# Will this change to a Trainium2 kernel pass its check?

The kernel runs 3 model parts in a row (dino, conformer, roberta) on the 8 cores of one Trainium2 chip. It is written with Tile and Bass and kept as a source tree under src/, which a build step joins into one file. The check builds it, runs it in the instruction-level simulator with the race detector on, and compares the outputs with a reference. The source before the change passes.

## The change

~~~diff
--- a/src/roberta/attention.py
+++ b/src/roberta/attention.py
@@ -1,7 +1,8 @@
 from src.common.matmul import Columns, add_bias, add_rows, copy
 from src.common.names import ACTF, ALU, BF16, P, spread_inner
-from src.common.softmax import divide, minus_max
+from src.common.softmax import divide
 from src.roberta.config import DH, DL, H, KD, KO, T, VP, col, half
+from src.roberta.guard import Guard
 from src.roberta.start import swapped
 from src.roberta.traffic import send
 class Attention:
@@ -9,7 +10,8 @@
         self.k, self.nc, self.layer = k, k.nc, layer
         self.qT, self.kT = (k.areas["acts"].tile([P, 4, T], BF16, n) for n in ("qT", "kT"))
         self.v = k.v_tiles[layer % 2]
-        self.ps, self.sums, self.mT, self.pT, self.mix, self.mixT = {}, {}, {}, {}, {}, {}
+        self.guard = Guard(k, self.qT, self.kT)
+        self.ps, self.sums, self.pT, self.mix, self.mixT = {}, {}, {}, {}, {}
     def v_mm(self, X, kks=range(KD)):
         k, w = self.k, self.k.w[self.layer, "w_v"]
         if kks[0] == 0:
@@ -52,47 +54,21 @@
             both = spread_inner(k.bias(bias, self.layer, 2 * g, 2), P)
             self.nc.vector.tensor_tensor(out=dst[:, cs, half(X)], in0=ps[:], in1=both, op=ALU.add)
         k.release(ps)
-    def scores(self, X, g):
-        k = self.k
-        s = self.ps["s", X, g] = k.bank([P, 2, 2, T], n=2)
-        for pair in range(2):
-            for par in range(2):
-                rows = slice(64 * par, 64 * (par + 1))
-                c = 2 * g + pair
-                k.mm(s[:, par, pair, :], self.qT[rows, c, half(X)], self.kT[rows, c, :], True, True)
-    def row_max(self, X, g):
-        s, m = self.ps["s", X, g], self.k.negm_tiles[2 * X + g]
-        minus_max(self.nc, m[:, 0:4], s[:].rearrange("p a b r -> p (a b) r"))
-        self.k.release(s)
-    def max_T(self, X, g):
-        k = self.k
-        ps = self.ps["mT", X, g] = k.bank([P, P], BF16)
-        for par in range(2):
-            k.transpose(ps[64 * par : 64 * (par + 1), :], k.negm_tiles[2 * X + g][:, 0:64])
-    def max_T_evac(self, X, g, on_act):
-        k, ps = self.k, self.ps["mT", X, g]
-        t = self.mT[X, g] = k.areas["small"].tile([P, P], BF16, "mT")
-        copy(self.nc, t[:], ps[:], on_act)
-        k.release(ps)
     def probs_mm(self, X, g):
         k = self.k
         st = self.ps["st", X, g] = k.bank([P, 2, 2, 2, P], n=2)
         for pair in range(2):
             c = 2 * g + pair
-            for par in range(2):
-                rows = slice(64 * par, 64 * (par + 1))
-                shift = self.mT[X, g][rows, :].unsqueeze(1).to_broadcast([64, 2, P])
-                k.mm(st[:, par, pair, :, :], k.sel[rows, 2 * par + pair, :], shift, True, False)
             for kc in range(2):
                 for par in range(2):
                     rows = slice(64 * par, 64 * (par + 1))
                     keys, queries = self.kT[rows, c, half(kc)], self.qT[rows, c, half(X)]
-                    k.mm(st[:, par, pair, kc, :], keys, queries, False, kc == 1)
+                    k.mm(st[:, par, pair, kc, :], keys, queries, True, True)
     def probs_exp(self, X, g):
         k, st = self.k, self.ps["st", X, g]
         p = self.pT[X, g] = k.areas["probs"].tile([P, 2, 2, 2, P], BF16, "pT")
         flat = lambda t: t[:].rearrange("p a b c q -> p (a b c q)")
-        self.nc.scalar.activation(out=flat(p), in_=flat(st), func=ACTF.Exp, scale=0.125)
+        self.nc.scalar.activation(out=flat(p), in_=flat(st), func=ACTF.Exp, scale=self.guard.scale[X][:])
         k.release(st)
     def values(self, X, g):
         k = self.k
@@ -107,7 +83,9 @@
         mix = self.mix[X, g] = k.areas["small"].tile([P, 256], BF16, "mix")
         rec = k.areas["small"].tile([P, 4], ps.dtype, "rec")
         self.nc.vector.reciprocal(rec[:], ps[:, :, DH])
-        divide(self.nc, mix[:].rearrange("p (h e) -> p h e", h=4), ps[:, :, 0:DH], rec[:])
+        by_head = mix[:].rearrange("p (h e) -> p h e", h=4)
+        divide(self.nc, by_head, ps[:, :, 0:DH], rec[:], self.guard.safe[X][:])
+        self.nc.vector.tensor_tensor(out=by_head, in0=by_head, in1=self.guard.outputs(X, g), op=ALU.add)
         k.release(ps)
     def mix_T(self, X, g):
         k = self.k
--- /dev/null
+++ b/src/roberta/guard.py
@@ -0,0 +1,85 @@
+import concourse.bass as bass
+from src.common.matmul import accumulate, turn_tiles
+from src.common.names import ALU, AXIS, BF16, F32, I32, P
+from src.common.softmax import RowSoftmax
+from src.roberta.config import DH, H, KF, T, half
+SAFE_SCORE = 60.0
+SCALE = 0.125
+SAFE_NORM = SAFE_SCORE / SCALE
+KEYS, QUERIES = range(2)
+def place(k):
+    nc, keep = k.nc, k.areas["keep"]
+    k.head_rows = keep.tile([P, 2], BF16, "head_rows")
+    nc.vector.memset(k.head_rows[:], 0.0)
+    for par in range(2):
+        nc.vector.memset(k.head_rows[DH * par : DH * (par + 1), par : par + 1], 1.0)
+    k.exact = keep.tile([P, 2 * H, DH], BF16, "exact")
+class Guard:
+    def __init__(self, k, qT, kT):
+        self.k, self.nc, self.sources = k, k.nc, (kT, qT)
+        k.nc.gpsimd.memset(k.exact[:], 0.0)
+        small = lambda name, X, dtype=F32, rows=P: k.areas["small"].tile([rows, 1], dtype, f"{name}{X}")
+        self.top, self.scale, self.safe = ([small(name, X) for X in range(2)] for name in ("top", "scale", "safe"))
+        self.too_large = [small("too_large", X, BF16) for X in range(2)]
+        self.unsafe = [small("unsafe", X, I32, 1) for X in range(2)]
+        self.squares, self.bank = {}, None
+    def square(self, what, X):
+        proof = int((what, X) == (QUERIES, 1))
+        if proof not in self.squares:
+            tile = self.k.areas["acts"].tile([P, KF, T], BF16, "hT")
+            self.squares[proof] = tile[:, 0:8, :].rearrange("p (w c) t -> p w c t", w=2)
+        x, to = self.sources[what][:, :, half(X)], self.squares[proof][:, what, :, half(X)]
+        self.nc.vector.tensor_tensor(out=to, in0=x, in1=x, op=ALU.mult)
+    def norms(self, what, X):
+        if self.bank is None:
+            self.bank, self.n = self.k.bank([P, 512]), 0
+        squares = self.squares[int((what, X) == (QUERIES, 1))]
+        for c in range(4):
+            out = self.bank[:, self.n : self.n + 2]
+            self.n += 2
+            self.k.mm(out, squares[:, what, c, half(X)], self.k.head_rows[:], True, True)
+    def find(self, X):
+        self.nc.vector.reduce_max(out=self.top[X][:], in_=self.bank[:, 0 : self.n], axis=AXIS.X)
+        others = self.top[0][:] if X else 0.0
+        self.nc.vector.tensor_scalar(self.too_large[X][:], self.top[X][:], others, SAFE_NORM, ALU.max, ALU.is_gt)
+    def gather(self, X):
+        self.k.mm(self.bank[:, 64:65], self.k.consts.ones[:], self.too_large[X][:], True, True)
+    def decide(self, X):
+        found, tensor_scalar = self.bank[:, 64:65], self.nc.vector.tensor_scalar
+        tensor_scalar(self.scale[X][:], found, 0.5, SCALE, ALU.is_le, ALU.mult)
+        tensor_scalar(self.unsafe[X][:], found[0:1], 0.5, None, ALU.is_gt)
+        tensor_scalar(self.safe[X][:], found, 0.5, None, ALU.is_le)
+        self.k.release(self.bank)
+        self.bank = None
+    def exact(self, X, v):
+        k, nc, tc = self.k, self.nc, self.k.tc
+        flag = nc.values_load(self.unsafe[X][:], min_val=0, max_val=1)
+        order = list(k.banks.free)
+        with tc.If(flag > 0):
+            heads = k.areas["acts"].tile([P, KF, T], BF16, "hT")
+            keys, queries = (heads[0:DH, H * i : H * (i + 1), :] for i in range(2))
+            for to, source in ((keys, self.sources[KEYS]), (queries, self.sources[QUERIES])):
+                for par in range(2):
+                    nc.vector.tensor_copy(to[:, par::2, :], source[DH * par : DH * (par + 1), :, :])
+            s, turned, out = k.bank([P, T]), k.bank([P, 2, P], BF16), k.bank([P, DH])
+            both = k.areas["small"].tile([P, 2, T], BF16, "x_prob", bufs=1)
+            prob, probT = both[:, 0, :], both[:, 1, :].rearrange("p (a b) -> p a b", a=2)
+            with tc.For_i(0, H) as h:
+                of_head = lambda x: x[:, bass.ds(h, 1), :].rearrange("p o t -> p (o t)")
+                nc.tensor.matmul(s[:], of_head(queries)[:, half(X)], of_head(keys), start=True, stop=True)
+                soft = RowSoftmax(nc, k.areas["small"], s[:], scale=SCALE)
+                soft.find_max()
+                soft.exp(prob)
+                turn_tiles(nc, lambda kc: turned[:, kc, :], lambda kc: prob[:, half(kc)], k.consts.ident[:], range(2))
+                nc.vector.tensor_copy(probT, turned[:])
+                v_of = lambda kc: v[:, kc, bass.ds(h, 1), 0:DH].rearrange("p o e -> p (o e)")
+                accumulate(nc, out[:], lambda kc: probT[:, kc, :], v_of, range(2))
+                soft.invert()
+                to = k.exact[:].rearrange("p (h x) e -> p h x e", x=2)[:, bass.ds(h, 1), X, :]
+                nc.vector.tensor_scalar_mul(to.rearrange("p o e -> p (o e)"), out[:], soft.inverse[:])
+            for t in (s, turned, out):
+                k.release(t)
+        k.banks.free = order
+    def outputs(self, X, g):
+        return self.k.exact[:].rearrange("p (h x) e -> p h x e", x=2)[:, 4 * g : 4 * g + 4, X, :]
+
--- a/src/roberta/plan.py
+++ b/src/roberta/plan.py
@@ -6,9 +6,9 @@
 from src.roberta.config import D, H, KD, NL, T, VP
 AREAS = (
     Area("x_in", 4),
-    Area("keep", 50),
+    Area("keep", 51),
     Area("raw", 8),
-    Area("small", 9, whole=True, bufs=2),
+    Area("small", 10, whole=True, bufs=2),
     Area("acts", 12),
     Area("probs", 4, bufs=2),
     Area("z", 4, bufs=2),
@@ -42,11 +42,9 @@
         keep = self.areas["keep"]
         self.x_T, self.y_T = (keep.tile([P, KD, T], BF16, n) for n in ("x_T", "y_T"))
         self.v_tiles = [keep.tile([P, 2, H, VP], BF16, f"v{i}") for i in range(2)]
-        self.negm_tiles = [keep.tile([P, 64], BF16, f"negm{i}") for i in range(4)]
         self.recv = [keep.tile([P, D], BF16, f"recv{i}") for i in range(4)]
         for X in range(2):
             self.u[0, X] = self.u[1, X] = keep.tile([P, D], BF16, f"u{X}")
-        self.sel = keep.tile([P, 4, P], BF16, "sel")
     def bias(self, name, layer, c, n=1):
         return self.vec(name, layer * self.vec.block_of(name).count(name) // NL + c, n)
     def affine(self, site, layer, kk):
--- a/src/roberta/stages.py
+++ b/src/roberta/stages.py
@@ -6,22 +6,22 @@
 from src.roberta.traffic import open_block
 FIRST = """
     TA0 cA0@a kA0 TA1 cA1@a qA0 kA1 TA2 cA2@a qA1 kA2 TA3 cA3@a columns qA2 kA3 qA3 KeA0@a KeA1@a QeA0 QeA1
-    VA0 VA1 TB0 cB0 TB1 cB1@a TB2 cB2 TB3 cB3@a VA2 VA3 VeA@a kB0 kB1 kB2 kB3 KeB0@a KeB1@a qB0 qB1 qB2 qB3
-    QeB1 QeB0 VB0 VB1 SA1 MA1 SA0 MA0 VB2 VB3 mTA1 mcA1@a VeB@a STA1 PA1 SB0 mTA0 mcA0 STA0 PA0 MB0
-    PVA1 DA1 mTB0 mcB0 PVA0 xTA1 xcA1@a DA0 STB0 xTA0 xcA0@a PB0 rsA SB1 RA1 OA10 OA11 uA1@a RA0 OA0 OA1 uA0@a
-    MB1 mTB1 mcB1 PVB0 DB0 STB1 PB1 xTB0 xcB0@a rsB RB1 PVB1 DB1 aA1
-    norm_columns xTB1 xcB1@a OB10 OB11 gelu uB1@a RB0 OB0 OB1 uB0@a aA0 w16@v gA nA0 z3@A1 z3@A0 tA0 nA1 tA1 eA4@a tA2 eA0 eA6
+    VA0 VA1 TB0 cB0 TB1 cB1@a TB2 cB2 TB3 cB3@a skA VA2 VA3 VeA@a kB0 kB1 kB2 kB3 nkA KeB0@a KeB1@a qB0 qB1 qB2 qB3
+    QeB1 QeB0 skB VB0 nkB VB1 sqA nqA fiA VB2 gaA deA sqB VB3 VeB@a STA0 PA0 STA1 PA1 rsA RA0 RA1 nqB fiB gaB deB exA
+    PVA0 DA0 STB0 PB0 PVA1 DA1 xTA0 xcA0 STB1 PB1 xTA1 xcA1 OA10 OA11 uA1@a OA0 OA1 uA0@a exB
+    rsB RB1 RB0 PVB0 DB0 PVB1 DB1 xTB0 xcB0@a xTB1 xcB1@a aA1
+    norm_columns OB10 OB11 gelu uB1@a OB0 OB1 uB0@a aA0 w16@v gA nA0 z3@A1 z3@A0 tA0 nA1 tA1 eA4@a tA2 eA0 eA6
     eA1 eA7 eA2 eA3 upA eA5@a yA0 yA1 yA2 geA4 geA5 geA6 geA0 geA1 geA7 yA3 geA12 geA8 geA9 geA2 geA3 geA13
     geA10 geA14 geA15 geA11
 """
 ATTENTION = """
     fuB1 VA0 QA2 QA0 KA2 VA1 KA0 VA2 QA1 KA1 QA3 QeA0@a faB0 faB1 {after_B} fgB@p fnB0 ftB0 fnB1 VA3 ftB1 feB4@a
-    KA3 ftB2 frB@p feB5@a KeA1@a feB0 feB1 VB0 feB2 feB3 feB6 feB7 KB2 KB3 VeA KB0 KB1 QeA1 KeB1 VB1 SA1 KeA0@a
-    KeB0@a MA1 SA0 MA0 VB2 RA0 QB0 QB1 QeB0@a VB3 VeB@a mTA1 mTA0 mcA0 mcA1@a SB0 MB0 STA0 PA0 STA1 PA1 QB2 mTB0
-    mcB0 PVA0 DA0 QB3 QeB1@a PVA1 DA1 xTA0 xcA0@a STB0 PB0 SB1 xTA1 xcA1 OA0 RA1 OA1 uA0@a OA10 OA11 uA1@a MB1
-    mTB1 mcB1 PVB0 DB0 STB1 PB1 RB1 xTB0 xcB0@a z1 PVB1 DB1 aA0 {after_A} z1 xTB1 xcB1@a RB0 aA1 gA@p nA0 nA1
-    OB10 OB11 gelu uB1@a OB0 OB1 {warm} tA0 tA1 tA2 eA0 uB0 eA1 eA6 eA2 eA7 eA4@a eA5@a eA3 upA yA0 geA0 geA1 geA2 geA3
-    yA1 geA4 yA2 geA8 geA9 geA5 geA10 yA3 geA11 geA6 geA7 geA12 geA13 geA14 geA15
+    KA3 ftB2 frB@p feB5@a KeA1@a feB0 feB1 VB0 feB2 feB3 feB6 feB7 KB2 KB3 VeA KB0 KB1 QeA1 KeB1 KeA0@a KeB0@a
+    VB1 skA sqA nkA nqA VB2 skB nkB fiA VB3 gaA deA VeB@a STA0 PA0 STA1 PA1 RA0 RA1 exA
+    PVA0 DA0 QB0 PVA1 DA1 QB1 QeB0@a xTA0 xcA0 QB2 xTA1 xcA1 QB3 QeB1@a OA0 OA1 uA0@a sqB nqB OA10 OA11 uA1@a
+    fiB gaB deB STB0 PB0 STB1 PB1 RB1 RB0 exB PVB0 DB0 z1 PVB1 DB1 aA0 {after_A} z1 xTB0 xcB0@a xTB1 xcB1@a
+    aA1 gA@p nA0 nA1 OB10 OB11 gelu uB1@a OB0 OB1 {warm} tA0 tA1 tA2 eA0 uB0 eA1 eA6 eA2 eA7 eA4@a eA5@a eA3 upA
+    yA0 geA0 geA1 geA2 geA3 yA1 geA4 yA2 geA8 geA9 geA5 geA10 yA3 geA11 geA6 geA7 geA12 geA13 geA14 geA15
 """
 def ffn(k, steps, layer, store):
     if layer == 0:
--- a/src/roberta/start.py
+++ b/src/roberta/start.py
@@ -1,6 +1,7 @@
 import concourse.bass as bass
 from src.common.matmul import copy
-from src.common.names import ALU, BF16, P, spread_inner
+from src.common.names import ALU, BF16, P
+from src.roberta import guard
 from src.roberta.config import D, DH, VP, feat, half
 def prepare(k):
     nc = k.nc
@@ -8,11 +9,7 @@
     k.load_rows()
     for t in k.v_tiles:
         nc.vector.memset(t[:, :, :, DH:VP], 1.0)
-    for t in k.negm_tiles:
-        nc.vector.memset(t[:], 0.0)
-    for par in range(2):
-        rows = slice(64 * par, 64 * (par + 1))
-        nc.vector.tensor_copy(k.sel[rows, :, :], spread_inner(k.consts.ident[rows, 64 * par : 64 * par + 4], P))
+    guard.place(k)
 def turn_input(k, X, g):
     ps = k.x_ps[X, g] = k.bank([P, 2, P], BF16)
     for j in range(2):
--- a/src/roberta/steps.py
+++ b/src/roberta/steps.py
@@ -4,6 +4,7 @@
 from src.common.stream import BRISK
 from src.roberta.attention import Attention
 from src.roberta.ffn import Ffn
+from src.roberta.guard import KEYS, QUERIES
 from src.roberta.norm import Norm
 from src.roberta.start import make_columns, read_input, start_residual, turn_input
 class Steps:
@@ -54,10 +55,14 @@
             "Q": lambda: att.qk_mm("w_q", X, n),
             "Ke": lambda: att.qk_evac("w_k", X, n, on_act),
             "Qe": lambda: att.qk_evac("w_q", X, n, on_act),
-            "S": lambda: att.scores(X, n),
-            "M": lambda: att.row_max(X, n),
-            "mT": lambda: att.max_T(X, n),
-            "mc": lambda: att.max_T_evac(X, n, on_act),
+            "sk": lambda: att.guard.square(KEYS, X),
+            "sq": lambda: att.guard.square(QUERIES, X),
+            "nk": lambda: att.guard.norms(KEYS, X),
+            "nq": lambda: att.guard.norms(QUERIES, X),
+            "fi": lambda: att.guard.find(X),
+            "ga": lambda: att.guard.gather(X),
+            "de": lambda: att.guard.decide(X),
+            "ex": lambda: att.guard.exact(X, att.v),
             "ST": lambda: att.probs_mm(X, n),
             "P": lambda: att.probs_exp(X, n),
             "PV": lambda: att.values(X, n),
~~~

## Review

The diff changes which tiles are taken from the areas keep, small and acts, and adds a Guard with a branch on a loaded flag. How are the areas of src/roberta/plan.py sized and ordered, and what lies in keep?

~~~text
$ cat -n src/roberta/plan.py | sed -n '1,75p'
1	from src.common.arena import Area
2	from src.common.names import BF16, F32, P
3	from src.common.program import Layer
4	from src.common.stream import weight
5	from src.common.vectors import ColumnBlocks, PoolVectors
6	from src.roberta.config import D, H, KD, NL, T, VP
7	AREAS = (
8	    Area("x_in", 4),
9	    Area("keep", 50),
10	    Area("raw", 8),
11	    Area("small", 9, whole=True, bufs=2),
12	    Area("acts", 12),
13	    Area("probs", 4, bufs=2),
14	    Area("z", 4, bufs=2),
15	    Area("zn", 4, bufs=2),
16	    Area("residuals", 6, bufs=3),
17	)
18	WEIGHTS = {
19	    "w_k": (2, 16, True), "w_q": (2, 16, True), "w_v": (2, 4, True),
20	    "w_o": (1, 4, False), "w_up": (1, 32, False), "w_down": (1, 4, False),
21	}
22	VECTOR_BLOCKS = ((("b_q", "b_k", "b_v", "b_up"), P), (("g_a", "b_a"), P), (("g_m", "b_m"), 2 * P))
23	PLACES = ((64, 0), (96, 32))
24	class Roberta(Layer):
25	    def __init__(self, prog, ins, out):
26	        super().__init__(prog, "roberta", AREAS, ins, out)
27	        self.x_in = self.areas["x_in"].tile([P, 2, D], BF16, "x_in")
28	        self.u, self.res, self.fin, self.x_ps, self.rows, self.counted = {}, {}, {}, {}, {}, {}
29	        self.last_pe = self.last_sum = None
30	        self.plan_loads()
31	    def plan_loads(self):
32	        self.w = {}
33	        for layer in range(NL):
34	            for name, (per, reads, packed) in WEIGHTS.items():
35	                if name == "w_down" and layer == NL - 1:
36	                    reads += 1
37	                self.w[layer, name] = weight(f"{name}{layer}", self.ins[name][layer, :, :], per, packed, reads)
38	        self.vec = ColumnBlocks(self.nc, self.ins, *VECTOR_BLOCKS)
39	        vectors = [load.on(self.nc.scalar) for load in self.vec.loads(self.areas["small"])]
40	        self.stream.plan(*vectors, *self.w.values())
41	    def place(self):
42	        keep = self.areas["keep"]
43	        self.x_T, self.y_T = (keep.tile([P, KD, T], BF16, n) for n in ("x_T", "y_T"))
44	        self.v_tiles = [keep.tile([P, 2, H, VP], BF16, f"v{i}") for i in range(2)]
45	        self.negm_tiles = [keep.tile([P, 64], BF16, f"negm{i}") for i in range(4)]
46	        self.recv = [keep.tile([P, D], BF16, f"recv{i}") for i in range(4)]
47	        for X in range(2):
48	            self.u[0, X] = self.u[1, X] = keep.tile([P, D], BF16, f"u{X}")
49	        self.sel = keep.tile([P, 4, P], BF16, "sel")
50	    def bias(self, name, layer, c, n=1):
51	        return self.vec(name, layer * self.vec.block_of(name).count(name) // NL + c, n)
52	    def affine(self, site, layer, kk):
53	        return tuple(self.vec(name, layer * KD + kk) for name in (("g_a", "b_a"), ("g_m", "b_m"))[site])
54	    def load_rows(self):
55	        ins, raw = self.ins, PoolVectors(self.nc, self.areas["raw"], 4, D)
56	        self.raw = raw
57	        raw.load(0, 3, ins["b_o"][0:1, :])
58	        for names, places in zip((("g_a", "b_a"), ("g_m", "b_m")), PLACES):
59	            for name, p in zip(names, places):
60	                raw.load(p, 0, ins[name][:, :])
61	        self.bo_row = self.areas["z"].tile([P, D], BF16, "bo_row", tag="z")
62	        raw.spread(self.bo_row[:], 0, 3)
63	        raw.load(PLACES[0][1], 0, ins["b_down"][:, :], add=True)
64	        raw.load(PLACES[1][1], 0, ins["b_o"][1:NL, :], add=True)
65	    def spread_rows(self):
66	        for layer in range(NL):
67	            for site in range(2):
68	                tiles = [self.areas["keep"].tile([P, D], BF16, f"row_{what}{site}{layer}") for what in "gs"]
69	                for t, p in zip(tiles, PLACES[site]):
70	                    self.raw.spread(t[:], p, layer)
71	                self.rows[site, layer] = tiles
72	        self.areas["raw"].end()
73	    def bank(self, shape, dtype=F32, n=1):
74	        return self.banks.bank(shape, dtype, n)
75	    def release(self, t):
~~~

The areas have sizes in fixed units, keep grows from 50 to 51 and small from 9 to 10, and other keep tiles are taken later in spread_rows. How does src/common/arena.py, imported at line 1 of plan.py, turn these numbers into bytes and slots?

~~~text
$ cat -n src/common/arena.py | sed -n '1,80p'
1	from concourse.tile import free_sbuf_bytes_per_partition
2	from src.common.names import BANK, BANKS, F32, bytes_of
3	GRAIN = 32
4	class Space:
5	    def __init__(self, size):
6	        self.free = [(0, size)]
7	    def take(self, n, high=False):
8	        gaps = reversed(self.free) if high else self.free
9	        gap = next((g for g in gaps if g[1] - g[0] >= n), None)
10	        if gap is None:
11	            return None
12	        first, end = gap
13	        at = end - n if high else first
14	        i = self.free.index(gap)
15	        self.free[i : i + 1] = [g for g in ((first, at), (at + n, end)) if g[0] < g[1]]
16	        return at
17	    def give(self, at, n):
18	        self.free = sorted([*self.free, (at, at + n)])
19	        joined = []
20	        for first, end in self.free:
21	            if joined and joined[-1][1] == first:
22	                joined[-1] = (joined[-1][0], end)
23	            else:
24	                joined.append((first, end))
25	        self.free = joined
26	class Memory:
27	    def __init__(self, pool, size, grain):
28	        self.pool, self.grain, self.space = pool, grain, Space(size)
29	        self.taken = {}
30	        self.tags = 0
31	    def grains(self, n):
32	        return -(-n // self.grain) * self.grain
33	    def take(self, n, who, high=False):
34	        n = self.grains(n)
35	        at = self.space.take(n, high)
36	        if at is None:
37	            raise MemoryError(f"{who} wants {n} bytes; free: {self.space.free}; taken:\n{self.map()}")
38	        self.taken[at] = n, who
39	        return at
40	    def give(self, at):
41	        n, _ = self.taken.pop(at)
42	        self.space.give(at, n)
43	    def map(self):
44	        return "\n".join(f"  {at:6d} {n:6d} {who}" for at, (n, who) in sorted(self.taken.items()))
45	    def place(self, at, shape, dtype, name, bufs=1, tag=None):
46	        self.tags += 1
47	        return self.pool.tile(shape, dtype, name=name, tag=tag or f"{name}.{self.tags}", bufs=bufs, offset=at)
48	class Arena:
49	    def __init__(self, tc, stack):
50	        size = free_sbuf_bytes_per_partition(tc) // GRAIN * GRAIN
51	        self.sbuf = Memory(stack.enter_context(tc.sbuf_pool(name="sbuf", bufs=1)), size, GRAIN)
52	        self.psum = Memory(stack.enter_context(tc.psum_pool(name="psum", bufs=1)), BANK * BANKS, BANK)
53	    def areas(self, layer, *areas):
54	        return {a.name: Lease(self.psum if a.banks else self.sbuf, layer, a) for a in areas}
55	class Area:
56	    def __init__(self, name, kib=0, banks=0, whole=False, bufs=1):
57	        self.name, self.banks, self.whole, self.bufs = name, banks, whole, bufs
58	        self.size = BANK * banks or 1024 * kib
59	class Ring:
60	    def __init__(self, at, size, bufs, tag):
61	        self.at, self.size, self.bufs, self.tag = at, size, bufs, tag
62	class Lease:
63	    def __init__(self, memory, layer, area):
64	        self.memory, self.area, self.name = memory, area, f"{layer} {area.name}"
65	        self.rings, self.used, self.at = {}, 0, None
66	    def tile(self, shape, dtype, name, tag=None, bufs=None):
67	        tag, bufs = tag or name, bufs or self.area.bufs
68	        if tag not in self.rings:
69	            size = self.memory.grains(bytes_of(shape, dtype))
70	            self.memory.tags += 1
71	            self.rings[tag] = Ring(self._take(size * bufs, tag), size, bufs, f"{self.name}.{tag}.{self.memory.tags}")
72	        ring = self.rings[tag]
73	        assert bytes_of(shape, dtype) <= ring.size, f"{name}: larger than the first tile of {ring.tag}"
74	        return self.memory.place(ring.at, shape, dtype, name, ring.bufs, ring.tag)
75	    def _take(self, n, tag):
76	        self.used += n
77	        if self.used > self.area.size:
78	            raise MemoryError(f"{self.name}: {self.used} bytes with {tag}, its plan says {self.area.size}")
79	        if not self.area.whole:
80	            return self.memory.take(n, f"{self.name}.{tag}")
~~~

Line 58 of arena.py counts the size of an area without banks in KiB. What does the present attention code do with the areas small and acts and the PSUM banks?

~~~text
$ cat -n src/roberta/attention.py | sed -n '1,80p'
1	from src.common.matmul import Columns, add_bias, add_rows, copy
2	from src.common.names import ACTF, ALU, BF16, P, spread_inner
3	from src.common.softmax import divide, minus_max
4	from src.roberta.config import DH, DL, H, KD, KO, T, VP, col, half
5	from src.roberta.start import swapped
6	from src.roberta.traffic import send
7	class Attention:
8	    def __init__(self, k, layer):
9	        self.k, self.nc, self.layer = k, k.nc, layer
10	        self.qT, self.kT = (k.areas["acts"].tile([P, 4, T], BF16, n) for n in ("qT", "kT"))
11	        self.v = k.v_tiles[layer % 2]
12	        self.ps, self.sums, self.mT, self.pT, self.mix, self.mixT = {}, {}, {}, {}, {}, {}
13	    def v_mm(self, X, kks=range(KD)):
14	        k, w = self.k, self.k.w[self.layer, "w_v"]
15	        if kks[0] == 0:
16	            self.ps["v", X] = k.bank([P, DL])
17	        for kk in kks:
18	            k.mm(self.ps["v", X][:], k.x_T[:, kk, half(X)], w(kk, 0, DL), kk == 0, kk == KD - 1)
19	    def v_evac(self, X, on_act):
20	        ps = self.ps["v", X]
21	        copy(self.nc, self.v[:, X, :, 0:DH], ps[:].rearrange("p (h e) -> p h e", h=H), on_act)
22	        self.k.release(ps)
23	    def _qk_sums(self, name, X, *groups):
24	        k, w = self.k, self.k.w[self.layer, name]
25	        for g in groups:
26	            self.ps[name, X, g] = k.bank([P, 2, P])
27	        dst = [self.ps[name, X, g][:, i, :] for g in groups for i in range(2)]
28	        w_of = lambda kk, j: w(kk, P * (2 * groups[0] + j), P)
29	        return Columns(self.nc, dst, 2, w_of, lambda kk: k.x_T[:, kk, half(X)], KD)
30	    def qk_mm(self, name, X, c):
31	        g, i = divmod(c, 2)
32	        if i == 0:
33	            self.sums[name, X, g] = self._qk_sums(name, X, g)
34	        self.k.last_pe = self.sums[name, X, g].whole(i)
35	    def qk_by_k(self, name, X, q):
36	        if q == 0:
37	            self.sums[name, X] = self._qk_sums(name, X, 0, 1)
38	        self.k.last_pe = self.sums[name, X].by_k(2 * q, 2 * q + 1)
39	    def qk_evac(self, name, X, g, on_act):
40	        k, ps, bias = self.k, self.ps[name, X, g], {"w_q": "b_q", "w_k": "b_k"}[name]
41	        dst = self.qT if name == "w_q" else self.kT
42	        cs = slice(2 * g, 2 * g + 2)
43	        if name == "w_q" and self.layer == 0:
44	            at = dst[:].rearrange("p c (x t) -> p c x t", t=P)[:, cs, swapped(k, X), :].rearrange("p c o t -> p c (o t)")
45	            both = spread_inner(k.bias(bias, self.layer, 2 * g, 2), P)
46	            self.nc.vector.tensor_tensor(out=at, in0=ps[:], in1=both, op=ALU.add)
47	        elif on_act:
48	            for i in range(2):
49	                c = 2 * g + i
50	                add_bias(self.nc, dst[:, c, half(X)], ps[:, i, :], k.bias(bias, self.layer, c), True)
51	        else:
52	            both = spread_inner(k.bias(bias, self.layer, 2 * g, 2), P)
53	            self.nc.vector.tensor_tensor(out=dst[:, cs, half(X)], in0=ps[:], in1=both, op=ALU.add)
54	        k.release(ps)
55	    def scores(self, X, g):
56	        k = self.k
57	        s = self.ps["s", X, g] = k.bank([P, 2, 2, T], n=2)
58	        for pair in range(2):
59	            for par in range(2):
60	                rows = slice(64 * par, 64 * (par + 1))
61	                c = 2 * g + pair
62	                k.mm(s[:, par, pair, :], self.qT[rows, c, half(X)], self.kT[rows, c, :], True, True)
63	    def row_max(self, X, g):
64	        s, m = self.ps["s", X, g], self.k.negm_tiles[2 * X + g]
65	        minus_max(self.nc, m[:, 0:4], s[:].rearrange("p a b r -> p (a b) r"))
66	        self.k.release(s)
67	    def max_T(self, X, g):
68	        k = self.k
69	        ps = self.ps["mT", X, g] = k.bank([P, P], BF16)
70	        for par in range(2):
71	            k.transpose(ps[64 * par : 64 * (par + 1), :], k.negm_tiles[2 * X + g][:, 0:64])
72	    def max_T_evac(self, X, g, on_act):
73	        k, ps = self.k, self.ps["mT", X, g]
74	        t = self.mT[X, g] = k.areas["small"].tile([P, P], BF16, "mT")
75	        copy(self.nc, t[:], ps[:], on_act)
76	        k.release(ps)
77	    def probs_mm(self, X, g):
78	        k = self.k
79	        st = self.ps["st", X, g] = k.bank([P, 2, 2, 2, P], n=2)
80	        for pair in range(2):
~~~

Arena lines 66 to 78 give each tag one ring, sized by its first tile times bufs, and refuse an area above its plan; attention.py stopped at line 80. Which rings do probs, mix, mixT and rec of attention.py lines 80 onward take, and in which head order is mix filled?

~~~text
$ cat -n src/roberta/attention.py | sed -n '80,150p'
80	        for pair in range(2):
81	            c = 2 * g + pair
82	            for par in range(2):
83	                rows = slice(64 * par, 64 * (par + 1))
84	                shift = self.mT[X, g][rows, :].unsqueeze(1).to_broadcast([64, 2, P])
85	                k.mm(st[:, par, pair, :, :], k.sel[rows, 2 * par + pair, :], shift, True, False)
86	            for kc in range(2):
87	                for par in range(2):
88	                    rows = slice(64 * par, 64 * (par + 1))
89	                    keys, queries = self.kT[rows, c, half(kc)], self.qT[rows, c, half(X)]
90	                    k.mm(st[:, par, pair, kc, :], keys, queries, False, kc == 1)
91	    def probs_exp(self, X, g):
92	        k, st = self.k, self.ps["st", X, g]
93	        p = self.pT[X, g] = k.areas["probs"].tile([P, 2, 2, 2, P], BF16, "pT")
94	        flat = lambda t: t[:].rearrange("p a b c q -> p (a b c q)")
95	        self.nc.scalar.activation(out=flat(p), in_=flat(st), func=ACTF.Exp, scale=0.125)
96	        k.release(st)
97	    def values(self, X, g):
98	        k = self.k
99	        ps = self.ps["pv", X, g] = k.bank([P, 4, VP])
100	        for i in range(4):
101	            pair, par = divmod(i, 2)
102	            for kc in range(2):
103	                v = self.v[:, kc, 4 * g + i, 0 : DH + 1]
104	                k.mm(ps[:, i, 0 : DH + 1], self.pT[X, g][:, par, pair, kc, :], v, kc == 0, kc == 1)
105	    def divide(self, X, g):
106	        k, ps = self.k, self.ps["pv", X, g]
107	        mix = self.mix[X, g] = k.areas["small"].tile([P, 256], BF16, "mix")
108	        rec = k.areas["small"].tile([P, 4], ps.dtype, "rec")
109	        self.nc.vector.reciprocal(rec[:], ps[:, :, DH])
110	        divide(self.nc, mix[:].rearrange("p (h e) -> p h e", h=4), ps[:, :, 0:DH], rec[:])
111	        k.release(ps)
112	    def mix_T(self, X, g):
113	        k = self.k
114	        if X not in self.mixT:
115	            self.mixT[X] = k.areas["small"].tile([P, KO, P], BF16, "mixT")
116	        ps = self.ps["xT", X, g] = k.bank([P, 2, P], BF16)
117	        for j in range(2):
118	            k.transpose(ps[:, j, :], self.mix[X, g][:, P * j : P * (j + 1)])
119	    def mix_T_evac(self, X, g, on_act):
120	        k, ps = self.k, self.ps["xT", X, g]
121	        for j in range(2):
122	            c = 2 * g + j
123	            add_bias(self.nc, self.mixT[X][:, c, :], ps[:, j, :], k.bias("b_v", self.layer, c), on_act)
124	        k.release(ps)
125	    def o_residual(self, X, ch):
126	        k = self.k
127	        ps = self.ps["o", X, ch] = k.bank([P, 512])
128	        k.last_pe = add_rows(self.nc, ps[:], k.consts.half_ident[:], k.res[0, X][:, col(ch)], first=True)
129	    def o_mm(self, X, ch, g):
130	        k, ps, w = self.k, self.ps["o", X, ch], self.k.w[self.layer, "w_o"]
131	        for kk in (2 * g, 2 * g + 1):
132	            k.mm(ps[:], self.mixT[X][:, kk, :], w(kk, col(ch).start, 512), False, kk == KO - 1)
133	    def o_send(self, X, ch, on_act=True):
134	        k, ps = self.k, self.ps["o", X, ch]
135	        copy(self.nc, k.u[0, X][:, col(ch)], ps[:], on_act)
136	        k.release(ps)
137	        send(k, 0, X, ch, k.u[0, X])
~~~

Arena line 77 raises when an area exceeds its plan, and the Guard of the diff takes tiles from small, keep and acts. Which lines of src/ take tiles from these areas, give the layer sizes, define the helpers the Guard calls, or build Attention and Ffn?

~~~text
$ grep -rnE 'areas\[|small\.tile|area\.tile|pool\.tile|^(H|D|DH|KD|KF|NL|T|VP|DL|KO)\b.*=|Attention\(|Ffn\(|def (divide|accumulate|turn_tiles|copy)|self\.inverse|class RowSoftmax' src
src/dino/down.py:19:    with k.areas["down"] as lease, k.areas["rows_ps"] as turned_ps:
src/dino/down.py:20:        ps = k.areas["down_ps"]
src/dino/down.py:52:    k.areas["mlp"].end()
src/dino/down.py:53:    k.areas["keep"].end()
src/dino/sidejobs.py:36:        self.run(lambda: k.vec.turn(bank, k.consts.ident), lambda: k.vec.store(k.areas["keep"]))
src/dino/config.py:2:T = 1152
src/dino/config.py:4:D = 1536
src/dino/config.py:6:H = 3
src/dino/start.py:13:        k.areas["ln1"] as lease,
src/dino/start.py:14:        k.areas["turned_ps"] as turn_ps,
src/dino/start.py:15:        k.areas["qk_ps"] as qk_ps,
src/dino/start.py:22:    k.areas["x_in"].end()
src/dino/start.py:127:        k.areas["x_in"].end(*(f"xt0_{i}" for i in range(3)), *(f"xt{c}" for c in range(1, NC)), "ln1_row")
src/dino/ln2.py:76:    lease = k.areas["ln2"]
src/dino/ln2.py:78:    bank = lambda i: k.areas["mlp_ps"].tile([P, 512], F32, f"b{i}")
src/dino/guard.py:9:    nc, keep = k.nc, k.areas["keep"]
src/dino/plan.py:38:        x_in, ins, keep = self.areas["x_in"], self.ins, self.areas["keep"]
src/dino/plan.py:94:        keep, att = self.areas["keep"], self.areas["attention"]
src/dino/plan.py:116:        mlp = self.areas["mlp"]
src/dino/attention.py:48:        def divided(at, acc, mix):
src/dino/attention.py:141:    with k.areas["exps"] as lease, k.areas["attention_ps"] as ps:
src/dino/attention.py:146:        with k.areas["exact"] as exact:
src/dino/attention.py:150:    k.areas["attention"].end()
src/dino/gate_up.py:22:    act = k.areas["gates"].tile([P, 2 * TL], F32, "act")
src/dino/gate_up.py:53:        banks = [k.areas["mlp_ps"].tile([P, 512], F32, f"b{b}") for b in (i, i + 1)]
src/dino/gate_up.py:63:        k.areas[name].end()
src/dino/gate_up.py:64:    k.areas["mlp"].end("h2all")
src/schedule.py:53:            bank = self.dino.areas["down_ps"].tile([P, 1024], BF16, "vectors", tag="down")
src/common/arena.py:47:        return self.pool.tile(shape, dtype, name=name, tag=tag or f"{name}.{self.tags}", bufs=bufs, offset=at)
src/common/home.py:23:    def copy_out(self, view, queue=None):
src/common/matmul.py:2:def accumulate(nc, out, lhs_of, rhs_of, ks, first=True, last=True, **how):
src/common/matmul.py:37:def turn_tiles(nc, dst_of, src_of, ident, ks):
src/common/matmul.py:41:def copy(nc, out, in_, on_act):
src/common/softmax.py:4:def divide(nc, out, acc, inverse, safe=None):
src/common/softmax.py:9:class RowSoftmax:
src/common/softmax.py:26:        self.inverse = self.small("inv")
src/common/softmax.py:27:        self.nc.vector.reduce_sum(out=self.inverse[:], in_=self.total[:], axis=AXIS.X)
src/common/softmax.py:28:        self.nc.vector.reciprocal(self.inverse[:], self.inverse[:])
src/roberta/stages.py:28:        k.areas["x_in"].end()
src/roberta/norm.py:10:        self.z = k.areas["z"].tile([P, D], BF16, "z")
(96 lines in all)
~~~

The diff gives divide a fifth argument, safe, and builds RowSoftmax from src/common/softmax.py; neither is printed in full yet. What does divide do with that argument, and which tiles does RowSoftmax take from small?

~~~text
$ cat -n src/common/softmax.py | sed -n '1,60p'
1	from src.common.names import ACTF, ALU, AXIS, F32, P, spread_inner
2	def minus_max(nc, out, scores):
3	    return nc.vector.tensor_reduce(out=out, in_=scores, axis=AXIS.X, op=ALU.max, negate=True)
4	def divide(nc, out, acc, inverse, safe=None):
5	    inverse = spread_inner(inverse, acc.shape[2])
6	    if safe is None:
7	        return nc.vector.tensor_tensor(out=out, in0=acc, in1=inverse, op=ALU.mult)
8	    return nc.vector.scalar_tensor_tensor(out=out, in0=acc, scalar=safe, in1=inverse, op0=ALU.mult, op1=ALU.mult)
9	class RowSoftmax:
10	    def __init__(self, nc, lease, *scores, scale=1.0, bufs=1):
11	        self.nc, self.scores, self.scale = nc, scores, scale
12	        self.small = lambda name, n=1: lease.tile([P, n], F32, f"{name}{n}", bufs=bufs)
13	    def find_max(self):
14	        n = len(self.scores)
15	        low, self.shift = self.small("low", n), self.small("shift")
16	        for i, part in enumerate(self.scores):
17	            minus_max(self.nc, low[:, i : i + 1], part)
18	        self.nc.vector.tensor_reduce(out=self.shift[:], in_=low[:], axis=AXIS.X, op=ALU.min)
19	        self.nc.vector.tensor_scalar_mul(self.shift[:], self.shift[:], self.scale)
20	    def exp(self, *outs):
21	        self.total = self.small("tot", len(outs))
22	        for i, (out, part) in enumerate(zip(outs, self.scores)):
23	            to = self.total[:, i : i + 1]
24	            self.nc.scalar.activation(out, part, ACTF.Exp, bias=self.shift[:], scale=self.scale, accum_out=to)
25	    def invert(self):
26	        self.inverse = self.small("inv")
27	        self.nc.vector.reduce_sum(out=self.inverse[:], in_=self.total[:], axis=AXIS.X)
28	        self.nc.vector.reciprocal(self.inverse[:], self.inverse[:])
~~~

divide takes safe as a scalar factor and RowSoftmax takes four small names, low, shift, tot and inv, one column each for one score part and one output; the area list broke off with only two roberta lines shown. Which roberta lines take tiles, set sizes, or build Attention and Ffn?

~~~text
$ grep -rnE 'areas\[|small\.|\.tile\(|^(H|D|DH|KD|KF|NL|T|VP|DL|KO|F)\b.*=|Attention\(|Ffn\(|\.end\(' src/roberta
src/roberta/stages.py:28:        k.areas["x_in"].end()
src/roberta/norm.py:10:        self.z = k.areas["z"].tile([P, D], BF16, "z")
src/roberta/norm.py:11:        self.moments = Moments(k.prog, k.areas["small"], 3, EPS)
src/roberta/norm.py:23:            self.zn = k.areas["zn"].tile([P, D], BF16, "zn")
src/roberta/norm.py:36:        res = self.k.areas["residuals"].tile([P, D], BF16, "res")
src/roberta/norm.py:42:        out = k.fin[self.X] = k.areas["residuals"].tile([P, D], BF16, "fin", tag="res")
src/roberta/config.py:3:NL = 3
src/roberta/config.py:4:T = 256
src/roberta/config.py:6:D = 1024
src/roberta/config.py:7:H = 8
src/roberta/config.py:8:DH = 64
src/roberta/config.py:9:DL = H * DH
src/roberta/config.py:10:F = 2048
src/roberta/config.py:11:KD, KO, KF = D // P, DL // P, F // P
src/roberta/config.py:12:VP = 66
src/roberta/start.py:28:        k.last_pe = k.vec.make(i, ps[:], k.consts.ident, k.areas["small"])
src/roberta/start.py:31:    res = k.res[0, X] = k.areas["residuals"].tile([P, D], BF16, "res")
src/roberta/plan.py:27:        self.x_in = self.areas["x_in"].tile([P, 2, D], BF16, "x_in")
src/roberta/plan.py:39:        vectors = [load.on(self.nc.scalar) for load in self.vec.loads(self.areas["small"])]
src/roberta/plan.py:42:        keep = self.areas["keep"]
src/roberta/plan.py:43:        self.x_T, self.y_T = (keep.tile([P, KD, T], BF16, n) for n in ("x_T", "y_T"))
src/roberta/plan.py:44:        self.v_tiles = [keep.tile([P, 2, H, VP], BF16, f"v{i}") for i in range(2)]
src/roberta/plan.py:45:        self.negm_tiles = [keep.tile([P, 64], BF16, f"negm{i}") for i in range(4)]
src/roberta/plan.py:46:        self.recv = [keep.tile([P, D], BF16, f"recv{i}") for i in range(4)]
src/roberta/plan.py:48:            self.u[0, X] = self.u[1, X] = keep.tile([P, D], BF16, f"u{X}")
src/roberta/plan.py:49:        self.sel = keep.tile([P, 4, P], BF16, "sel")
src/roberta/plan.py:55:        ins, raw = self.ins, PoolVectors(self.nc, self.areas["raw"], 4, D)
src/roberta/plan.py:61:        self.bo_row = self.areas["z"].tile([P, D], BF16, "bo_row", tag="z")
src/roberta/plan.py:68:                tiles = [self.areas["keep"].tile([P, D], BF16, f"row_{what}{site}{layer}") for what in "gs"]
src/roberta/plan.py:72:        self.areas["raw"].end()
src/roberta/steps.py:12:        self.att, self.ffn = Attention(k, layer), Ffn(k, layer)
src/roberta/attention.py:10:        self.qT, self.kT = (k.areas["acts"].tile([P, 4, T], BF16, n) for n in ("qT", "kT"))
src/roberta/attention.py:74:        t = self.mT[X, g] = k.areas["small"].tile([P, P], BF16, "mT")
src/roberta/attention.py:93:        p = self.pT[X, g] = k.areas["probs"].tile([P, 2, 2, 2, P], BF16, "pT")
src/roberta/attention.py:107:        mix = self.mix[X, g] = k.areas["small"].tile([P, 256], BF16, "mix")
src/roberta/attention.py:108:        rec = k.areas["small"].tile([P, 4], ps.dtype, "rec")
src/roberta/attention.py:115:            self.mixT[X] = k.areas["small"].tile([P, KO, P], BF16, "mixT")
src/roberta/ffn.py:14:            self.hT = self.k.areas["acts"].tile([P, KF, T], BF16, "hT")
~~~

divide and RowSoftmax are now known but not the stage runner; the schedule strings of the diff lie in src/roberta/stages.py. In what order are Attention and Ffn run around FIRST and ATTENTION, and when does the area x_in end?

~~~text
$ cat -n src/roberta/stages.py | sed -n '1,80p'
1	from src.common.arena import BankQueue
2	from src.common.home import HOME_SENT
3	from src.common.names import ALU
4	from src.roberta.config import NL
5	from src.roberta.steps import Steps
6	from src.roberta.traffic import open_block
7	FIRST = """
8	    TA0 cA0@a kA0 TA1 cA1@a qA0 kA1 TA2 cA2@a qA1 kA2 TA3 cA3@a columns qA2 kA3 qA3 KeA0@a KeA1@a QeA0 QeA1
9	    VA0 VA1 TB0 cB0 TB1 cB1@a TB2 cB2 TB3 cB3@a VA2 VA3 VeA@a kB0 kB1 kB2 kB3 KeB0@a KeB1@a qB0 qB1 qB2 qB3
10	    QeB1 QeB0 VB0 VB1 SA1 MA1 SA0 MA0 VB2 VB3 mTA1 mcA1@a VeB@a STA1 PA1 SB0 mTA0 mcA0 STA0 PA0 MB0
11	    PVA1 DA1 mTB0 mcB0 PVA0 xTA1 xcA1@a DA0 STB0 xTA0 xcA0@a PB0 rsA SB1 RA1 OA10 OA11 uA1@a RA0 OA0 OA1 uA0@a
12	    MB1 mTB1 mcB1 PVB0 DB0 STB1 PB1 xTB0 xcB0@a rsB RB1 PVB1 DB1 aA1
13	    norm_columns xTB1 xcB1@a OB10 OB11 gelu uB1@a RB0 OB0 OB1 uB0@a aA0 w16@v gA nA0 z3@A1 z3@A0 tA0 nA1 tA1 eA4@a tA2 eA0 eA6
14	    eA1 eA7 eA2 eA3 upA eA5@a yA0 yA1 yA2 geA4 geA5 geA6 geA0 geA1 geA7 yA3 geA12 geA8 geA9 geA2 geA3 geA13
15	    geA10 geA14 geA15 geA11
16	"""
17	ATTENTION = """
18	    fuB1 VA0 QA2 QA0 KA2 VA1 KA0 VA2 QA1 KA1 QA3 QeA0@a faB0 faB1 {after_B} fgB@p fnB0 ftB0 fnB1 VA3 ftB1 feB4@a
19	    KA3 ftB2 frB@p feB5@a KeA1@a feB0 feB1 VB0 feB2 feB3 feB6 feB7 KB2 KB3 VeA KB0 KB1 QeA1 KeB1 VB1 SA1 KeA0@a
20	    KeB0@a MA1 SA0 MA0 VB2 RA0 QB0 QB1 QeB0@a VB3 VeB@a mTA1 mTA0 mcA0 mcA1@a SB0 MB0 STA0 PA0 STA1 PA1 QB2 mTB0
21	    mcB0 PVA0 DA0 QB3 QeB1@a PVA1 DA1 xTA0 xcA0@a STB0 PB0 SB1 xTA1 xcA1 OA0 RA1 OA1 uA0@a OA10 OA11 uA1@a MB1
22	    mTB1 mcB1 PVB0 DB0 STB1 PB1 RB1 xTB0 xcB0@a z1 PVB1 DB1 aA0 {after_A} z1 xTB1 xcB1@a RB0 aA1 gA@p nA0 nA1
23	    OB10 OB11 gelu uB1@a OB0 OB1 {warm} tA0 tA1 tA2 eA0 uB0 eA1 eA6 eA2 eA7 eA4@a eA5@a eA3 upA yA0 geA0 geA1 geA2 geA3
24	    yA1 geA4 yA2 geA8 geA9 geA5 geA10 yA3 geA11 geA6 geA7 geA12 geA13 geA14 geA15
25	"""
26	def ffn(k, steps, layer, store):
27	    if layer == 0:
28	        k.areas["x_in"].end()
29	        k.spread_rows()
30	        scratch = k.consts.scratch[:, 0:1]
31	        k.nc.gpsimd.tensor_tensor(out=scratch, in0=scratch, in1=scratch, op=ALU.add)
32	    steps("w10 rA aB0 aB1 gB nB0 nB1" if layer == 0 else "w14 rA aB0 aB1 gB@p nB0 nB1")
33	    steps("DNA0 DNA1 tB0 eB0 eB1 eB2 eB3 tB1 tB2 eB4 eB5 eB6 eB7 DNA2")
34	    steps.ffn.up(1, range(0, 2))
35	    steps("DNA3 fuA0 fuA1 rB")
36	    steps.ffn.up(1, range(2, 4))
37	    steps("w6")
38	    if layer == 0:
39	        store(4)
40	    steps.ffn.up_pipeline(1, range(4, 9))
41	    steps("faA0 faA1 fgA@p fnA0 fnA1 frA@p")
42	    steps.ffn.up(1, range(9, 10))
43	    steps.ffn.up_pipeline(1, range(10, 15))
44	    steps.ffn.up(1, range(15, 16))
45	    steps("exp dnB0 dnB1 dnB2 dnB3 fuB0 ftA0 feA0 feA1 feA2 feA3 ftA1 ftA2 feA4@a feA5@a feA6@a feA7@a")
46	    steps("dnB10 dnB11 dnB12 dnB13")
47	def last_ffn(k, steps, store):
48	    steps("rA aB0 aB1 gB@p nB0 nB1")
49	    steps("dnA0 dnA1 dnA2 dnA3 fuA0 tB0 eB0 eB1 eB2 eB3 tB1 tB2 eB4 eB5 eB6 eB7")
50	    steps("dnA10 dnA11 dnA12 dnA13 fuA1 rB faA0 faA1 fgA@p")
51	    store(8, k.last_pe)
52	    steps.norm(1, 0).finish_half()
53	    steps.ffn.up(1, range(0, 1))
54	    steps.ffn.up_pipeline(1, range(1, 15))
55	    steps.ffn.up(1, range(15, 16))
56	    steps("exp_ln dnB0 dnB1 dnB2 dnB3 fuB0 dnB20 dnB21 dnB22 dnB23 fuB2 faB0 dnB30 dnB31 dnB32 dnB33 fuB3 faB2 faB3")
57	    steps("fgB@x")
58	    steps.norm(1, 1).finish_half()
59	def layers(k, store):
60	    k.banks = BankQueue(k.arena.psum)
61	    open_block(k)
62	    steps = None
63	    for layer in range(NL):
64	        steps = Steps(k, layer, steps)
65	        if layer == 0:
66	            steps(FIRST)
67	        else:
68	            k.banks.order()
69	            after_B, after_A, warm = ("w16@v", "w16@v", "z3@A0 z2@A1") if layer == 1 else ("w16@v", "w12@v", "z3")
70	            steps(ATTENTION.format(after_A=after_A, after_B=after_B, warm=warm))
71	        if layer < NL - 1:
72	            ffn(k, steps, layer, store)
73	        else:
74	            last_ffn(k, steps, store)
75	    k.exchange.sent(HOME_SENT, [t[:] for t in k.fin.values()], block=True)
~~~

Config, plan.py and the diff give the new keep as 8192 for x_T and y_T, 4224 for v, 8192 for recv, 4096 for u, 24576 for rows, 2048 for exact and 32 for head_rows: 51360 of 52224. How does src/roberta/steps.py parse new names such as fiA, gaA, deA and exA?

~~~text
$ cat -n src/roberta/steps.py | sed -n '1,80p'
1	import re
2	from src.common.names import ACTF
3	from src.common.norm import EXP, NEWTON, POW
4	from src.common.stream import BRISK
5	from src.roberta.attention import Attention
6	from src.roberta.ffn import Ffn
7	from src.roberta.norm import Norm
8	from src.roberta.start import make_columns, read_input, start_residual, turn_input
9	class Steps:
10	    def __init__(self, k, layer, prev):
11	        self.k, self.layer, self.prev = k, layer, prev
12	        self.att, self.ffn = Attention(k, layer), Ffn(k, layer)
13	        self.norms = {}
14	    def norm(self, site, X):
15	        if (site, X) not in self.norms:
16	            self.norms[site, X] = Norm(self.k, site, self.layer, X)
17	        return self.norms[site, X]
18	    def ffn_side(self):
19	        return self if self.ffn.started or self.prev is None else self.prev
20	    def __call__(self, text):
21	        for token in text.split():
22	            self.run(token)
23	    def run(self, token):
24	        k, att, ffn = self.k, self.att, self.ffn
25	        if token in ("exp", "gelu"):
26	            return k.prog.preload(ACTF.Exp if token == "exp" else ACTF.Gelu_apprx_tanh)
27	        if token == "exp_ln":
28	            return k.prog.preload_exp_ln()
29	        if token in ("columns", "norm_columns"):
30	            return make_columns(k, *((0,) if token == "columns" else (1, 2)))
31	        if weights := re.fullmatch(r"w(\d+)(@v)?", token):
32	            behind = k.last_sum if weights.group(2) else k.last_pe
33	            return k.stream.run_kib(256 * int(weights.group(1)), behind=behind, depth=BRISK)
34	        if throwaway := re.fullmatch(r"z(\d+)(?:@(f?)([AB])(\d))?", token):
35	            n, site, half_name, ch = throwaway.groups()
36	            return k.warm(int(n), k.counted[site == "f", "AB".index(half_name), int(ch)] if half_name else None)
37	        token, _, engine = token.partition("@")
38	        on_act = engine == "a"
39	        kind, half_name, index = re.fullmatch(r"([A-Za-z]+?)([AB])(\d*)", token).groups()
40	        X, n = "AB".index(half_name), int(index or 0)
41	        if kind in ("a", "g", "n", "t", "e", "r", "fa", "fg", "fn", "ft", "fe", "fr"):
42	            site = int(kind[0] == "f")
43	            owner = self.ffn_side() if site else self
44	            return self.norm_step(owner.norm(site, X), site, kind[-1], n, on_act, engine)
45	        return {
46	            "T": lambda: turn_input(k, X, n),
47	            "c": lambda: read_input(k, X, n, on_act),
48	            "k": lambda: att.qk_by_k("w_k", X, n),
49	            "q": lambda: att.qk_by_k("w_q", X, n),
50	            "rs": lambda: start_residual(k, X),
51	            "V": lambda: att.v_mm(X, (2 * n, 2 * n + 1)),
52	            "Ve": lambda: att.v_evac(X, on_act),
53	            "K": lambda: att.qk_mm("w_k", X, n),
54	            "Q": lambda: att.qk_mm("w_q", X, n),
55	            "Ke": lambda: att.qk_evac("w_k", X, n, on_act),
56	            "Qe": lambda: att.qk_evac("w_q", X, n, on_act),
57	            "S": lambda: att.scores(X, n),
58	            "M": lambda: att.row_max(X, n),
59	            "mT": lambda: att.max_T(X, n),
60	            "mc": lambda: att.max_T_evac(X, n, on_act),
61	            "ST": lambda: att.probs_mm(X, n),
62	            "P": lambda: att.probs_exp(X, n),
63	            "PV": lambda: att.values(X, n),
64	            "D": lambda: att.divide(X, n),
65	            "xT": lambda: att.mix_T(X, n),
66	            "xc": lambda: att.mix_T_evac(X, n, on_act),
67	            "R": lambda: att.o_residual(X, n),
68	            "O": lambda: att.o_mm(X, n // 10, n % 10),
69	            "u": lambda: att.o_send(X, n, on_act),
70	            "up": lambda: ffn.up_first(X),
71	            "y": lambda: ffn.up_second(X, n),
72	            "ge": lambda: ffn.gelu_four(X, *divmod(n, 4)),
73	            "dn": lambda: ffn.down_mm(X, n // 10, range(4 * (n % 10), 4 * (n % 10) + 4)),
74	            "DN": lambda: ffn.down_both(X, range(4 * n, 4 * n + 4)),
75	            "fu": lambda: self.ffn_side().ffn.down_send(X, n),
76	        }[kind]()
77	    def norm_step(self, norm, site, kind, n, on_act, engine):
78	        k = self.k
79	        if kind == "e":
80	            return norm.evacuate(n, on_act)
~~~

The small area gains ten one-column tags in two slots (640 bytes), x_prob (1024) and four RowSoftmax tags (128) against mT (512). How does the rest of src/common/arena.py release leases and hand out banks, on which Guard.exact and its restored order lean?

~~~text
$ cat -n src/common/arena.py | sed -n '79,158p'
79	        if not self.area.whole:
80	            return self.memory.take(n, f"{self.name}.{tag}")
81	        if self.at is None:
82	            self.at = self.memory.take(self.area.size, self.name)
83	        return self.at + self.used - n
84	    def end(self, *tags):
85	        if self.area.whole:
86	            assert not tags, "it ends as a whole"
87	            self.memory.give(self.at)
88	            self.rings, self.used, self.at = {}, 0, None
89	            return
90	        for tag in tags or list(self.rings):
91	            ring = self.rings.pop(tag)
92	            self.used -= ring.size * ring.bufs
93	            self.memory.give(ring.at)
94	    def __enter__(self):
95	        return self
96	    def __exit__(self, kind, *_):
97	        if kind is None:
98	            self.end()
99	class BankQueue:
100	    def __init__(self, psum):
101	        self.psum, self.at = psum, psum.take(BANK * BANKS, "banks")
102	        self.free = list(range(BANKS))
103	        self.held = {}
104	    def bank(self, shape, dtype=F32, n=1):
105	        free = self.free
106	        starts = [b for b in free if n == 1 or (b % 2 == 0 and b + 1 in free)]
107	        first = min(starts, key=lambda b: max(free.index(b + i) for i in range(n)))
108	        for i in range(n):
109	            free.remove(first + i)
110	        t = self.psum.place(self.at + BANK * first, shape, dtype, f"b{first}")
111	        self.held[id(t)] = (t, range(first, first + n))
112	        return t
113	    def release(self, t):
114	        self.free.extend(self.held.pop(id(t))[1])
115	    def order(self):
116	        ((_, (held,)),) = self.held.values()
117	        self.free.sort(key=lambda b: (b // 2 != held // 2, b))
118	    def end(self):
119	        assert not self.held
120	        self.psum.give(self.at)
~~~

Which tiles do the moments of norm.py line 11 and the column vectors of plan.py line 39 and start.py line 28 take from small, whose plan is 10 KiB after the diff?

~~~text
$ grep -rnE '\.tile\(|class |def small|def (loads|make|store)|bufs=' src/common
src/common/norm.py:7:class Moments:
src/common/norm.py:10:        self.stats = lease.tile([P, chunks, 6], F32, "stats", tag=f"stats{chunks}", bufs=2)
src/common/norm.py:12:    def small(self, name, dtype=F32, width=1, bufs=2):
src/common/norm.py:13:        return self.lease.tile([P, width], dtype, name, bufs=bufs)[0 : self.n]
src/common/norm.py:21:        mv = self.small("mv", width=2, bufs=3)
src/common/norm.py:31:        self.ve = self.small("ve", bufs=3)
src/common/norm.py:35:        self.rstd = self.small("rs", bufs=3)
src/common/norm.py:41:        self.rstd = self.small("rs", bufs=3)
src/common/norm.py:45:        ve, self.rstd = self.small("ve", bufs=3), self.small("rs", bufs=3)
src/common/arena.py:4:class Space:
src/common/arena.py:26:class Memory:
src/common/arena.py:45:    def place(self, at, shape, dtype, name, bufs=1, tag=None):
src/common/arena.py:47:        return self.pool.tile(shape, dtype, name=name, tag=tag or f"{name}.{self.tags}", bufs=bufs, offset=at)
src/common/arena.py:48:class Arena:
src/common/arena.py:51:        self.sbuf = Memory(stack.enter_context(tc.sbuf_pool(name="sbuf", bufs=1)), size, GRAIN)
src/common/arena.py:52:        self.psum = Memory(stack.enter_context(tc.psum_pool(name="psum", bufs=1)), BANK * BANKS, BANK)
src/common/arena.py:55:class Area:
src/common/arena.py:56:    def __init__(self, name, kib=0, banks=0, whole=False, bufs=1):
src/common/arena.py:59:class Ring:
src/common/arena.py:62:class Lease:
src/common/arena.py:66:    def tile(self, shape, dtype, name, tag=None, bufs=None):
src/common/arena.py:99:class BankQueue:
src/common/home.py:5:class Home:
src/common/home.py:18:    def store(self, *views):
src/common/home.py:25:class Backlog:
src/common/stream.py:5:class Load:
src/common/stream.py:23:class Weight:
src/common/stream.py:53:class Stream:
src/common/order.py:9:class Apart:
src/common/order.py:17:class Counters:
src/common/order.py:27:class Runner:
src/common/order.py:39:class HandOff:
src/common/order.py:48:class Done(dict):
src/common/constants.py:2:class Constants:
src/common/constants.py:7:        t = self.lease.tile(shape, dtype, name)
src/common/constants.py:28:            t = self.lease.tile([P, 1], F32, f"eps{len(self.eps)}")
src/common/vectors.py:8:class ColumnVectors:
src/common/vectors.py:16:        self.rows = lease.tile([self.total, self.width], BF16, f"{self.name}_rows")
src/common/vectors.py:25:    def store(self, lease):
src/common/vectors.py:27:        self.cols = lease.tile([P, w * self.total], F32, f"{self.name}_cols")
(61 lines in all)
~~~

steps.py line 39 parses the new kinds, and line 41 does not catch fi. In the new ATTENTION, Guard.exact copies all of qT at exA, while QeB0 and QeB1 stand later. Does the library hold a check, at build or run, for reads of a tile's unwritten part?

~~~text
$ grep -rnE '[Uu]ninit|[Uu]nwritten|never written|not (been )?written|read.before.writ|without.*(writer|being written)' lib/concourse
(library or docs, not printed)
~~~

The grep answered yes: bass_interp_rust.pyi lines 453 to 465 describe a runtime check, on by default, that raises on unwritten bytes or another tensor's. It fires for Guard.exact only if its branch runs. Is the forecast, with that hazard left open, borne out?

## Verdict

1. The row maximum leaves the exponent; Guard bounds the scores by squared head norms, sets scale and safe, and keeps an exact path under a flag.
2. keep: old 50816 of 51200 bytes; new 51360 of 52224 (plan.py 43-49, 68, config.py, the diff). Closed against arena.py 77. The small area gains 640+1024+128 and loses 512 bytes against 1024 more; its vector tiles were not all read, so it is open, likely fits. Total SBUF is also open.
3. probs has two slots (plan.py 13, attention.py 93). The new strings place PVA0 and PVA1, the readers at attention.py 104, before PB0 and PB1 need the slots in ATTENTION; in FIRST PVA0 precedes PB0 and PVA1 precedes PB1. Closed.
4. Banks: arena.py 105-114 needs an even free pair. At STB0 in FIRST only RA0 and RA1 are held, and at most two of four pairs are lost. The order is restored after the branch. Closed.
5. hT: squares end at nqB before heads of exA in FIRST; in ATTENTION exA precedes sqB. Both precede upA. No slot cycle seen.
6. Where a half X is found unsafe, scale 0 keeps the exponent finite and softmax.py 8 multiplies by safe, then 0; the tile exact is zeroed when each Guard is built.
7. Heaviest risk: in ATTENTION exA copies all of qT before QeB0 and QeB1, a bad read if the branch runs. Open; check inputs are likely safe, so the branch is likely skipped.

Forecast: passes.

## The check

~~~text
tile_stack_dino_conformer_roberta_b.py: 49 modules, 3608 lines
Relative error of output 0 in the simulator: 2.994e-03
Relative error of output 1 in the simulator: 4.664e-03
Relative error of output 2 in the simulator: 7.109e-03
1 passed
~~~

## What the pass rests on

The check passed, so the forecast passes was right; the open points on sums and on qT did not fire. The two slots of probs let PA1 run before PVA0 has read the tile of PA0. Does one slot stop the kernel at the build?

The two slots of the probs area guard the order PA0 PA1 before PVA0 in both new strings: the pT tile of group 0 must live beside that of group 1, because values in src/roberta/attention.py line 104 before the change reads it later. With one slot, the tile of PA1 waits for the release of the tile of PA0, whose last readers, the matmuls of PVA0, stand behind PA1 in the program. With the `tc.If` of exA between PA1 and PVA0, Tile's scheduler should find a cycle and refuse the kernel.

~~~diff
--- a/src/roberta/plan.py
+++ b/src/roberta/plan.py
@@ -10,7 +10,7 @@
     Area("raw", 8),
     Area("small", 10, whole=True, bufs=2),
     Area("acts", 12),
-    Area("probs", 4, bufs=2),
+    Area("probs", 4, bufs=1),
     Area("z", 4, bufs=2),
     Area("zn", 4, bufs=2),
     Area("residuals", 6, bufs=3),
~~~

Likely a deadlock at the build: Tile's scheduler should report a wait for a tile slot of pT in the probs area, with the exponent of PA1 waiting for the release that follows PVA0; no core should run.

~~~text
tile_stack_dino_conformer_roberta_b.py: 49 modules, 3608 lines
E   concourse.bass_interp.DeadlockException: Deadlock detected!
E   Tile pT_19100 (needed by I-19101, InstActivation from src/roberta/attention.py:71) is waiting for a slot of tag 'roberta probs.pT.709' of pool 'sbuf' (bufs=1); all of that tag's slots are held by pT_19089.
E   If the tiles on a line above must be live at the same time, raise bufs= for their tag or give some of them another tag.
E   If tiles on the same bytes must be live at the same time, give one of them other bytes, for example with offset= or a larger ring window.
Core 0 deadlocked waiting for tile slot pT_19100 (space=SB, bytes=262144, tag=Some("roberta probs.pT.709_sbuf_95")) in I-19101
(cores stuck: [0]; every core's waits and its program are in check.log)
1 failed
~~~

## Why

The probs area in src/roberta/plan.py gives tile pT two slots. In both new strings of src/roberta/stages.py, PA0 and PA1 stand before PVA0, whose matmuls read the pT of PA0. With bufs=1, Tile's scheduler stopped at the build: one pT, needed by the activation at src/roberta/attention.py line 71, waited for the slot held by another. That run varies the slot count alone; it does not show what exA, between PA1 and PVA0, adds to the deadlock. With the check of unwritten bytes on by default, the pass shows that the branch of exA in ATTENTION was not taken, so its copy of qT ahead of QeB0 and QeB1 did not run and stays open. To carry away: where two exponents stood ahead of the values matmuls that read the first one's pT, two slots held, and one slot, tried on the changed kernel, failed.

Read before the verdict: src/roberta/plan.py:1-75, src/common/arena.py:1-80, src/roberta/attention.py:1-80, src/roberta/attention.py:80-150, src/common/softmax.py:1-60, src/roberta/stages.py:1-80, src/roberta/steps.py:1-80, src/common/arena.py:79-158.
